# Will this change to a Trainium2 kernel pass its check?

The kernel runs 3 model parts in a row (retnet, t5enc, opt) on the 8 cores of one Trainium2 chip. It is written with Tile and Bass and kept as a source tree under src/, which a build step joins into one file. The check builds it, runs it in the instruction-level simulator with the race detector on, and compares the outputs with a reference. The source before the change passes.

## The change

~~~diff
--- a/src/opt/steps.py
+++ b/src/opt/steps.py
@@ -45,11 +45,14 @@
     L.net = Net(L.plan, L.block)
     make_plan(L)
     L.plan.trace(L.tc)
+def finish(L):
+    L.exchange.finish()
+    seen_by_sync(L.tc, L.exchange.counted, L.stream.counted)
 STEPS = {
     "tiles": lambda L: L.allocate(), "consts": state.constants, "late_consts": state.late_constants,
     "vectors": loads.load_vectors, "columns": state.turn_vectors,
     **{f"w_{key}": lambda L, key=key: L.w[key, 0].load_now() for key in "qkvo"},
-    "open": open_block, "close": lambda L: L.exchange.close(), "finish": lambda L: L.exchange.finish(),
+    "open": open_block, "close": lambda L: L.exchange.close(), "finish": finish,
     "table": lambda L: L.nc.scalar.preload_act_table_set("natural_log_exp_and_others"),
     "n": norm.normalize, "t": norm.turn_first, "plan": run_plan,
 }
--- a/src/schedule.py
+++ b/src/schedule.py
@@ -7,9 +7,9 @@
 from src.t5enc import plan as t5enc_plan
 from src.t5enc import steps as t5enc
 RETNET_TO_T5ENC = (
-    ("retnet", "hold"), ("t5enc", "load_attention"), ("retnet", "D1 D2 D3 D4 E5 close"),
-    ("t5enc", "gains x0 x1 x2 r0 k0,0 q0,0 k1,0 q1,0 x3"), ("retnet", "S0 S1 S2 S3"), ("t5enc", "x4 x5"),
-    ("retnet", "S4 S5"), ("t5enc", "load_out load_ffn r1 k0,1 open_first"),
+    ("retnet", "hold"), ("t5enc", "load_attention"), ("retnet", "D1 D2 D3 D4"), ("t5enc", "gains x0"),
+    ("retnet", "E5 close"), ("t5enc", "x1 x2 k0,0 r0 q0,0 k1,0 q1,0 x3"), ("retnet", "S0 S1 S2 S3"),
+    ("t5enc", "x4 x5"), ("retnet", "S4 S5"), ("t5enc", "load_out load_ffn k0,1 r1 open_first"),
 )
 keep_apart(
     retnet_plan.PLACES, "hr wdn wdn3 x1 x1_early hidT",
--- a/src/t5enc/plan.py
+++ b/src/t5enc/plan.py
@@ -33,5 +33,5 @@
         ("lo", 32, 2), ("ssown", 4 * HALF), ("ssall0", 4 * HALF), ("nmax", 32, 4), ("rsum", 32, 4)),
     within=(0, CONSTANTS),
 )
-SETS = {"acc": (7, 6), "turned": (4, 5), "down": (5, 6)}
+SETS = {"acc": (7, 6), "turned": (4, 5), "R": (3, 2), "down": (5, 6)}
 
--- a/src/t5enc/start.py
+++ b/src/t5enc/start.py
@@ -33,7 +33,7 @@
     ms = L.tile("ms", [P, TH], F32, slot=1)
     mean_square(nc, ms[:], L.ss[:, cols], EPS, 1.0)
     rsqrt_pow(nc, L.rstd[:, cols], ms[:], L.minus_half)
-    spread(L, split_rstd(L, L.rstd[:, cols], h), L.R[:, h * HALF : (h + 1) * HALF], "acc")
+    spread(L, split_rstd(L, L.rstd[:, cols], h), L.R[:, h * HALF : (h + 1) * HALF], "R")
 def split_rstd(L, rstd, slot=0):
     hi, lo = (L.tile(name, [P, TH], slot=slot) for name in ("hi", "lo"))
     split(L.nc, hi[:], lo[:], rstd)
~~~

## Review

The change touches finish in src/opt/steps.py, the order list in src/schedule.py, a new bank set R in src/t5enc/plan.py and its use in src/t5enc/start.py. How does the schedule chain the three kernels, and what does it keep apart?

~~~text
$ cat -n src/schedule.py | sed -n '1,39p'
1	from src.common.arena import banks_apart, keep_apart
2	from src.common.steps import run
3	from src.opt import plan as opt_plan
4	from src.opt import steps as opt
5	from src.retnet import plan as retnet_plan
6	from src.retnet import steps as retnet
7	from src.t5enc import plan as t5enc_plan
8	from src.t5enc import steps as t5enc
9	RETNET_TO_T5ENC = (
10	    ("retnet", "hold"), ("t5enc", "load_attention"), ("retnet", "D1 D2 D3 D4 E5 close"),
11	    ("t5enc", "gains x0 x1 x2 r0 k0,0 q0,0 k1,0 q1,0 x3"), ("retnet", "S0 S1 S2 S3"), ("t5enc", "x4 x5"),
12	    ("retnet", "S4 S5"), ("t5enc", "load_out load_ffn r1 k0,1 open_first"),
13	)
14	keep_apart(
15	    retnet_plan.PLACES, "hr wdn wdn3 x1 x1_early hidT",
16	    t5enc_plan.PLACES, "x xs xT wk wq wv Z kT qT v junk ones flip gv gv2 gT gT2 ms rstd hi lo")
17	banks_apart(retnet_plan.SETS, "out", t5enc_plan.SETS, "turned acc")
18	T5ENC_TO_OPT = (
19	    ("opt", "tiles vectors"), ("t5enc", t5enc.LAST), ("opt", "w_q w_k table columns0 columns1"),
20	    ("t5enc", "D0 D1 D2 hold_rows"), ("opt", "w_v w_o consts n0"), ("t5enc", "close"), ("opt", "open"),
21	    ("t5enc", "D3"), ("opt", "t0 n1"), ("t5enc", "D4"), ("opt", "t1 n2"), ("t5enc", "D5,0,2 D5,1,2"),
22	    ("opt", "t2 late_consts"),
23	)
24	keep_apart(
25	    t5enc_plan.PLACES, "hidall1 hidall1_last wd x1res yown late_rows more_rows last_rows", opt_plan.PLACES,
26	    "rows xn_full w0 h m mix hid stats res1 bias mask eps bn mv rstd first_gb first_gb32 vrow vcol own_gb own_gb32")
27	banks_apart(t5enc_plan.SETS, "down", opt_plan.SETS, "acc t")
28	ORDER = (
29	    ("retnet", "begin"), ("retnet", retnet.ATTENTION), ("retnet", retnet.FFN),
30	    ("t5enc", "tiles load_gains"), ("retnet", retnet.LAST),
31	    *RETNET_TO_T5ENC,
32	    ("t5enc", t5enc.ATTENTION), ("t5enc", t5enc.FFN),
33	    *T5ENC_TO_OPT,
34	    ("opt", "plan finish close"),
35	)
36	def trace(layers):
37	    steps = {"retnet": retnet.STEPS, "t5enc": t5enc.STEPS, "opt": opt.STEPS}
38	    for name, order in ORDER:
39	        run(layers[name], order, steps[name])
~~~

The change moves the spread of rstd in src/t5enc/start.py from set acc to set R. Which PSUM banks, engines and tiles does spread use?

~~~text
$ cat -n src/t5enc/start.py | sed -n '1,48p'
1	from src.common.consts import flipped_identity
2	from src.common.hw import D, F32, KT, OWN, P
3	from src.common.norms import mean_square, rsqrt_pow, split, square_sum
4	from src.common.pe import times_gains, turned, vector_columns
5	from src.t5enc.config import EPS, HALF, PAIRS, T, TH, TT
6	def start_tiles(L):
7	    nc = L.nc
8	    L.ones = L.tile("ones", [P, P])
9	    nc.vector.memset(L.ones[:], 1.0)
10	    L.flip = L.tile("flip", [P, P])
11	    flipped_identity(nc, L.flip, L.ones)
12	    L.xT = L.tile("xT", [P, KT, T])
13	    L.ss = L.tile("ms", [P, TT], F32, slot=0)
14	    L.R = L.tile("R", [P, T], F32)
15	    L.kT = L.tile("kT", [P, PAIRS, T])
16	    L.qT = L.tile("qT", [P, PAIRS, TT, P])
17	    L.v = L.tile("v", [P, TT, OWN])
18	    L.rstd = L.tile("rstd", [P, TT], F32)
19	def turn_gains(L):
20	    L.gT = vector_columns(L, "gT", L.gv, "acc")
21	    L.gT2 = vector_columns(L, "gT2", L.gv2, "acc")
22	def take(L, tt):
23	    nc, n = L.nc, KT // 2
24	    for part in range(2):
25	        pieces = [L.x[:, kt // 2, tt, kt % 2 * P : (kt % 2 + 1) * P] for kt in range(part * n, (part + 1) * n)]
26	        ps = turned(L, pieces, "turned")
27	        kts = slice(part * n, (part + 1) * n)
28	        times_gains(nc, L.xT[:, kts, tt * P : (tt + 1) * P], ps[:], L.gT[:, kts])
29	    junk = L.tile("junk", [P, D // OWN, OWN])
30	    square_sum(nc, junk[:], L.x[:, :, tt, :], L.ss[:, tt : tt + 1], D**-0.5)
31	def statistics(L, h):
32	    nc, cols = L.nc, slice(h * TH, (h + 1) * TH)
33	    ms = L.tile("ms", [P, TH], F32, slot=1)
34	    mean_square(nc, ms[:], L.ss[:, cols], EPS, 1.0)
35	    rsqrt_pow(nc, L.rstd[:, cols], ms[:], L.minus_half)
36	    spread(L, split_rstd(L, L.rstd[:, cols], h), L.R[:, h * HALF : (h + 1) * HALF], "acc")
37	def split_rstd(L, rstd, slot=0):
38	    hi, lo = (L.tile(name, [P, TH], slot=slot) for name in ("hi", "lo"))
39	    split(L.nc, hi[:], lo[:], rstd)
40	    return hi, lo
41	def spread(L, pair, out, bank):
42	    nc = L.nc
43	    ps = L.bank("R", [P, TH, P], F32, bank)
44	    for i in range(TH):
45	        for n, part in enumerate(pair):
46	            column = part[:, i : i + 1].broadcast_to([P, P])
47	            nc.tensor.matmul(ps[:, i, :], column, L.ident[:], start=n == 0, stop=n == 1)
48	    nc.scalar.copy(out, ps[:].rearrange("p a b -> p (a b)"))
~~~

Src/schedule.py line 8 imports src/t5enc/steps.py, where the step names r0, k0,0, x0 and open_first are likely defined. What does each reordered t5enc step do?

~~~text
$ cat -n src/t5enc/steps.py | sed -n '1,74p'
1	from src.common.handover import HandOver
2	from src.common.hw import CORES, F32, OWN, P
3	from src.common.program import Layer
4	from src.common.steps import Fillers
5	from src.t5enc import attention, ffn, loads, outproj, qkv, start
6	from src.t5enc.config import FT, HALF, PAIRS, T, TT
7	from src.t5enc.down import down, late_rows
8	from src.t5enc.plan import PLACES, SETS
9	ATTENTION = """
10	addk1,1 addv0 addv1 addv2 addv3 addv4 addv5 addq0,1
11	u0,3.2 u1,3.2 u2,4.2 u3,4.2 u4,1.8 u5 drain t4 mix0,0
12	addq1,1 n5 s6 b6 fill0.8 t5 e6 fill0.8 mix1,0 last_up
13	s7 b7 e7 n6 drain u8 u9
14	o0,0,0 o0,0,1 X0,0 u10 o0,1,0 o0,1,1 X0,1 u11 ss0,6 mix0,1 t10 n11
15	"""
16	FFN = """
17	gate0,0,0 gate0,1,0 t11 up0,0,0 mix1,1 up0,1,0 chain0,7 close
18	open_second gate0,0,1 load_down up0,0,1 gate0,1,1 up0,1,1 spread0,4 hid0,0 hid0,1
19	o1,0,0 o1,0,1 X1,0 o1,1,0 o1,1,1 X1,1 gate0,2,0 up0,2,0 ss1,4 close
20	open_hidden gate0,2,1 up0,2,1 hid0,2 gate0,3 up0,3 hid0,3 gate0,4 up0,4 hid0,4
21	gate1,0 chain1,7 up1,0 spread1,4 hid1,0 gate1,1 up1,1 hid1,1 gate1,2 up1,2 hid1,2 gate1,3 up1,3 hid1,3 close
22	"""
23	LAST = "open_rows gate1,4 up1,4 hid1,4 hold_hidden"
24	class T5Encoder(Layer):
25	    def __init__(self, program):
26	        super().__init__(program, "t5enc", 1, PLACES, SETS)
27	        self.fill = Fillers()
28	        self.PT, self.y1, self.sq, self.gu = {}, {}, {}, {}
29	    def inlet(self):
30	        self.x = self.tile("x", [P, CORES, TT, OWN])
31	        self.xs = self.tile("xs", [P, TT, OWN])
32	        return HandOver([self.x], lambda b: self.x[:, :, b, :], lambda b: self.xs[:, b, :])
33	def open_first(L):
34	    L.u = attention.units(L)
35	    L.mixown = L.tile("mix", [P, PAIRS, T])
36	    L.mixall = L.tiles("mixall", [P, PAIRS, CORES, HALF])
37	    L.x1g, L.x1res = (L.tile(name, [P, 2, T]) for name in ("x1g", "x1res"))
38	    L.x1all = [L.tile("x1all0", [P, 2, CORES, HALF])]
39	    L.ssall = [L.tile("ssall0", [CORES, 2, HALF])]
40	    L.exchange.open([*L.mixall, L.x1all[0], L.ssall[0]], sems=7)
41	def open_second(L):
42	    L.Rh = L.tile("Rh", [P, T], F32)
43	    places = [[("hidall0", j) for j in range(FT)], [("hidall1", j) for j in range(FT - 1)] + [("hidall1_last", 0)]]
44	    L.hidall = [[L.tile(name, [P, CORES, HALF], slot=j) for name, j in half] for half in places]
45	    L.x1all.append(L.tile("x1all1", [P, 2, CORES, HALF]))
46	    L.ssall.append(L.tile("ssall1", [CORES, 2, HALF]))
47	    L.hidden_block = L.exchange.open([*L.hidall[0][:2], L.x1all[1], L.ssall[1]], sems=5)
48	def open_hidden(L):
49	    L.hidden_block = L.exchange.open(L.hidall[0][2:] + L.hidall[1], sems=8, stream="hidden")
50	def open_rows(L):
51	    L.rows_block = L.exchange.open([*L.next.tiles, *late_rows(L)], sems=7, stream="rows")
52	def now(L, chunks):
53	    for _, emit in chunks:
54	        emit()
55	STEPS = {
56	    "open_first": open_first, "open_second": open_second, "open_hidden": open_hidden, "open_rows": open_rows,
57	    "close": lambda L: L.exchange.close(),
58	    "tiles": start.start_tiles, "load_gains": loads.load_gains, "load_attention": loads.load_attention,
59	    "load_out": loads.load_output_weights, "load_ffn": loads.load_ffn, "last_up": loads.load_last_up,
60	    "load_down": loads.load_down,
61	    "gains": start.turn_gains, "x": start.take, "r": start.statistics,
62	    "k": lambda L, pair, h: now(L, qkv.project_kq(L, "k", pair, h)),
63	    "q": lambda L, pair, h: now(L, qkv.project_kq(L, "q", pair, h)),
64	    "addk": lambda L, pair, h: L.fill.add(qkv.project_kq(L, "k", pair, h)),
65	    "addq": lambda L, pair, h: L.fill.add(qkv.project_kq(L, "q", pair, h)),
66	    "addv": lambda L, tt: L.fill.add(qkv.project_v(L, tt)),
67	    "fill": lambda L, budget: L.fill.run(budget), "drain": lambda L: L.fill.drain(),
68	    "u": attention.unit_step, "s": lambda L, i: L.u[i].scores(), "b": lambda L, i: L.u[i].bias_max(),
69	    "e": lambda L, i: L.u[i].exp(), "n": lambda L, i: L.u[i].normalize(), "t": lambda L, i: L.u[i].transpose(),
70	    "mix": attention.mix, "o": outproj.project_mix, "X": outproj.finish_x1, "ss": outproj.square_sums,
71	    "chain": outproj.rstd_chain, "spread": outproj.rstd_spread,
72	    "gate": ffn.gate, "up": ffn.up, "hid": ffn.hidden, "D": down,
73	    "hold_hidden": lambda L: L.stream.hold(L.hidden_rows), "hold_rows": lambda L: L.stream.hold(L.next.arrival),
74	}
~~~

src/t5enc/steps.py lines 61 to 63 showed r as start.statistics, which fills L.R, and k as qkv.project_kq run at once. The new order puts k0,0 before r0 and k0,1 before r1, so an unwritten R is the first hazard. Does project_kq read L.R?

~~~text
$ cat -n src/t5enc/qkv.py | sed -n '1,20p'
1	from src.common.hw import ALU, KT, OWN, P
2	from src.common.pe import Sum, times_rows
3	from src.t5enc.config import HALF, TH
4	def project_kq(L, which, pair, h):
5	    weights = {"k": L.wk, "q": L.wq}[which]
6	    evacuate = {"k": _evacuate_k, "q": _evacuate_q}[which]
7	    cols = slice(h * HALF, (h + 1) * HALF)
8	    mine = slice(pair * P, (pair + 1) * P)
9	    total = Sum(L, which, [P, HALF], KT, lambda kt: (weights[:, kt, mine], L.xT[:, kt, cols]), "acc")
10	    return total.chunks(4, 0.79, lambda ps: evacuate(L, ps, pair, h))
11	def _evacuate_k(L, ps, pair, h):
12	    cols = slice(h * HALF, (h + 1) * HALF)
13	    L.nc.vector.tensor_tensor(out=L.kT[:, pair, cols], in0=ps[:], in1=L.R[:, cols], op=ALU.mult)
14	def _evacuate_q(L, ps, pair, h):
15	    L.nc.vector.scalar_tensor_tensor(
16	        out=L.qT[:, pair, h * TH : (h + 1) * TH, ::-1], in0=ps[:].rearrange("p (a b) -> p a b", b=P), scalar=0.125,
17	        in1=L.R[:, h * HALF : (h + 1) * HALF].rearrange("p (a b) -> p a b", b=P), op0=ALU.mult, op1=ALU.mult)
18	def project_v(L, tt):
19	    total = Sum(L, "v", [P, OWN], KT, lambda kt: (L.xT[:, kt, tt * P : (tt + 1) * P], L.wv[:, kt, :]), "acc")
20	    return total.chunks(4, 0.52, lambda ps: times_rows(L.nc, L.v[:, tt, :], ps[:], L.rstd[:, tt : tt + 1]))
~~~

The change sets banks 3 and 2 for R, while src/schedule.py line 17 passes only turned and acc to banks_apart, and names retnet_plan.SETS with out among its sets. Second hazard: retnet and t5enc sharing PSUM banks. Which PSUM banks does each retnet set hold?

~~~text
$ cat -n src/retnet/plan.py | sed -n '1,40p'
1	from src.common.arena import lay, plan
2	from src.common.floor import CONSTANTS, R1, R3, R7
3	from src.common.hw import CORES, KT, OWN, P
4	from src.retnet.config import DK, DV, FIRST, H, LATER_WORDS, NB, NE, NJ, X1_WORDS
5	BLOCK_T = 2 * KT * P
6	MIX = 2 * H * NE * P
7	X1 = 2 * CORES * X1_WORDS
8	VALUES = 81920
9	TURNED = VALUES + 3 * X1
10	PROJ = TURNED + 24672
11	LATE = R7 - 5952
12	SCALARS = "bn mv ve negm rstd shift ss2 mse2 rs2".split()
13	PLACES = plan(
14	    lay(R1, ("own_rows", 1056), ("ones", 2 * P), ("ga8", 2 * OWN)),
15	    lay(R1 + 2048, ("xown", 2 * LATER_WORDS)),
16	    lay(R1 + 3 * MIX,
17	        ("xr", 3 * CORES * OWN * 2), ("cs", 2 * NB * P, 2), ("gap", 4 * NB * P), ("zero", 1024), ("squares", 1024)),
18	    lay(R1, ("mr", MIX, NB)),
19	    lay(R3, ("wo", 2 * H * NE * OWN), ("wup", 2 * CORES * NJ * DV)),
20	    lay(VALUES, ("V", 2 * DV, NB), ("qk", 8 * P, NB)),
21	    lay(VALUES, ("x1r", X1, 3)),
22	    lay(TURNED, ("xT", BLOCK_T, len(FIRST)), ("xall", 2 * CORES * LATER_WORDS)),
23	    lay(TURNED, ("wdn", BLOCK_T, 3)),
24	    lay(TURNED + 4 * BLOCK_T + 2048, ("x1", 4 * OWN, NB - 2)),
25	    lay(PROJ,
26	        ("wq", 2 * KT * DK), ("wk", 2 * KT * DK), ("wv", 2 * KT * DV), ("wg", 2 * KT * DV),
27	        ("turn", 2 * NB * P, 2), ("rope", 8 * P, 4)),
28	    lay(PROJ, ("hr", MIX, NB), ("x1r5", X1), ("hid", 2 * DV, 2)),
29	    lay(LATE,
30	        ("pT", 2 * NB * P, 2), ("mixg", 2 * DV, 2), *((name, 32, 2) for name in SCALARS),
31	        ("gaT", 64), ("own_cols", 32), ("sums", 64), ("ss", 32), ("ss_later", 32), ("mse", 32)),
32	    lay(R7, ("x1r_early", X1, 2), ("xs", 2 * NB * OWN), ("wdn3", BLOCK_T), ("x1_early", 4 * OWN, 2)),
33	    lay(R7 + 17472, ("fade", 4 * NB * P), ("sg", 2 * DV, 3)),
34	    lay(R7 + 17472, ("hidT", 2 * DV, NB)),
35	    lay(R7 + 23616,
36	        ("mixT", 2 * DV, 4), ("x1s", 2 * X1_WORDS, 3), ("x1b", 2 * OWN, 2), ("x1junk", 2 * OWN),
37	        ("rs", 32), ("rv", 32), ("leps", 32), ("mse16", 32)),
38	    within=(0, CONSTANTS),
39	)
40	SETS = {"any": tuple(range(8)), "out": (0, 1, 2, 3)}
~~~

Line 13 of src/t5enc/qkv.py showed that evacuating k multiplies by L.R, so k0,0 ahead of r0 may read an unwritten R; R (3, 2) also overlaps retnet out (0 to 3). In src/common/pe.py, does chunks emit the evacuation within its last chunk, or later?

~~~text
$ cat -n src/common/pe.py | sed -n '1,68p'
1	from src.common.hw import ACT, ALU, BF, F32, P
2	def accumulate(nc, out, pairs, first=True, last=True):
3	    pairs = list(pairs)
4	    for i, (weights, moving) in enumerate(pairs):
5	        one = nc.tensor.matmul(out, weights, moving, start=first and i == 0, stop=last and i == len(pairs) - 1)
6	    return one
7	def product(layer, name, shape, pairs, at="any"):
8	    ps = layer.bank(name, shape, F32, at)
9	    layer.last_mm = accumulate(layer.nc, ps[:], pairs)
10	    return ps
11	class Sum:
12	    def __init__(self, layer, name, shape, n, pair, at="any", ends=True):
13	        self.layer, self.bank = layer, lambda: layer.bank(name, shape, F32, at)
14	        self.n, self.pair, self.ends = n, pair, ends
15	        self.done, self.ps = 0, None
16	    def open(self):
17	        if self.ps is None:
18	            self.ps = self.bank()
19	        return self.ps
20	    def run(self, count=None):
21	        self.open()
22	        end = self.n if count is None else self.done + count
23	        pairs = map(self.pair, range(self.done, end))
24	        one = accumulate(self.layer.nc, self.ps[:], pairs, self.done == 0, self.ends and end == self.n)
25	        self.done, self.layer.last_mm = end, one
26	        return one
27	    def chunks(self, count, cost, finish):
28	        def emit():
29	            self.run(count)
30	            if self.done == self.n:
31	                finish(self.ps)
32	        return [(cost, emit)] * (self.n // count)
33	def warm_up(nc, out, zeros, n):
34	    for _ in range(n):
35	        nc.tensor.matmul(out, zeros[:, 0:P], zeros[:], start=True, stop=True)
36	def turn(nc, out, pieces, ident):
37	    for i, src in enumerate(pieces):
38	        n, m = src.shape
39	        one = nc.tensor.transpose(out[0:m, i, 0:n], src, ident[0:n, 0:n])
40	    return one
41	def turned(layer, pieces, at="any"):
42	    ps = layer.bank("turned", [P, len(pieces), P], BF, at)
43	    turn(layer.nc, ps, pieces, layer.ident)
44	    return ps
45	def columns_of(rows, n):
46	    return [rows[:, j::n] for j in range(n)]
47	def vector_columns(layer, name, rows, at):
48	    pieces = [rows[:]] if rows.shape[0] > 1 else columns_of(rows, rows.shape[1] // P)
49	    n = max(rows.shape[0], len(pieces))
50	    ps = layer.bank(name, [P, n, 2] if len(pieces) > 1 else [P, 1, n], BF, at)
51	    out = layer.tile(name, [P, n], F32)
52	    if len(pieces) > 1:
53	        for i, src in enumerate(pieces):
54	            layer.nc.tensor.transpose(ps[:, i, 0:1], src, layer.ident[0:1, 0:1])
55	        layer.nc.vector.tensor_copy(out[:], ps[:, :, 0])
56	    else:
57	        layer.nc.tensor.transpose(ps[:, 0, :], pieces[0], layer.ident[0:n, 0:n])
58	        layer.nc.vector.tensor_copy(out[:], ps[:, 0, :])
59	    return out
60	def times_gains(nc, out, ps, gains):
61	    shape = [P, ps.shape[1], ps.shape[2]]
62	    return nc.vector.tensor_tensor(out=out, in0=ps, in1=gains.unsqueeze(2).to_broadcast(shape), op=ALU.mult)
63	def gains_and_bias(nc, out, ps, gain, bias, on_act=False):
64	    if on_act:
65	        return nc.scalar.activation(out, ps, ACT.Identity, bias=bias, scale=gain)
66	    return nc.vector.tensor_scalar(out, ps, gain, bias, ALU.mult, ALU.add)
67	def times_rows(nc, out, ps, factor, function=ACT.Copy):
68	    return nc.scalar.activation(out, ps, function, scale=factor)
~~~

Src/t5enc/start.py line 14 allocates R in start_tiles and line 36 passes its half to spread. Which lines of src/ write, read or allocate a tile named L.R, so that any write ahead of k0,0 shows?

~~~text
$ grep -rnE 'L\.R\b|"R"|\bspread\(|memset' src
src/retnet/start.py:11:    nc.vector.memset(L.zero[:], 0.0)
src/retnet/start.py:13:    nc.gpsimd.memset(L.ones[:], 1.0)
src/common/consts.py:7:    nc.gpsimd.memset(tile[:], 0.0)
src/common/consts.py:25:        nc.gpsimd.memset(self.minus_half[:], -0.5)
src/opt/sums.py:6:def spread(L, key, layer, c, sums, opened, closed, res, biased):
src/opt/mlp.py:39:    return spread(L, "d", layer, c, sums, opened, closed, L.res[0][c], biased)
src/opt/state.py:59:        nc.gpsimd.memset(stats[:], 0.0)
src/opt/state.py:60:    nc.gpsimd.memset(L.mask[:], 0.0)
src/opt/state.py:62:    nc.vector.memset(L.eps[:], EPS)
src/opt/state.py:65:        L.nc.gpsimd.memset(stat[:], 0.0)
src/opt/outproj.py:15:    arrived, own = spread(L, "o", layer, c, sums, done, list(done.values()), L.res[1][c], prev)
src/t5enc/start.py:9:    nc.vector.memset(L.ones[:], 1.0)
src/t5enc/start.py:14:    L.R = L.tile("R", [P, T], F32)
src/t5enc/start.py:36:    spread(L, split_rstd(L, L.rstd[:, cols], h), L.R[:, h * HALF : (h + 1) * HALF], "acc")
src/t5enc/start.py:41:def spread(L, pair, out, bank):
src/t5enc/start.py:43:    ps = L.bank("R", [P, TH, P], F32, bank)
src/t5enc/plan.py:26:    lay(OWNED, ("xs", 2 * TT * OWN), ("x1res", 4 * T), ("mix", 2 * PAIRS * T), ("x1g", 4 * T), ("R", 4 * T)),
src/t5enc/outproj.py:44:    spread(L, L.second_pair, L.Rh[:, half * HALF : (half + 1) * HALF], bank)
src/t5enc/qkv.py:13:    L.nc.vector.tensor_tensor(out=L.kT[:, pair, cols], in0=ps[:], in1=L.R[:, cols], op=ALU.mult)
src/t5enc/qkv.py:17:        in1=L.R[:, h * HALF : (h + 1) * HALF].rearrange("p (a b) -> p a b", b=P), op0=ALU.mult, op1=ALU.mult)
~~~

Src/common/pe.py lines 27 to 32 run finish inside the last chunk, and the grep shows spread in src/t5enc/start.py line 36 as the writer of L.R, so k0,0 reads R first. Unwritten read: which lines of lib/concourse speak of an uninitialized or unwritten tile, at build or in the simulator?

~~~text
$ grep -rnE '[Uu]ninit|unwritten|never written|before (it is|being) written|not been written|read before|no writer|without (a )?writ' lib/concourse
(library or docs, not printed)
~~~

Docs/ may state the rule on reads. Unwritten read: which lines of docs/ say what happens when a tile is read before any write, at build or in simulation?

~~~text
$ grep -rnE '[Uu]ninit|unwritten|never written|before .*writ|NaN|poison|stale' docs
(library or docs, not printed)
~~~

The grep in lib/concourse/bass_interp_rust.pyi pointed to lines 453 to 465 for the test of unwritten reads. Unwritten read: what does that stub say the test raises on, and is it on by default?

~~~text
$ cat -n lib/concourse/bass_interp_rust.pyi | sed -n '440,480p'
(library or docs, not printed)
~~~

The stub showed that the simulator's default test raises on unwritten bytes or another tensor's. The docs grep pointed to docs/trainium-docs/programming-models/02-tile.md line 63, on tiles that share bytes. What does the page say around it of a tile's first write?

~~~text
$ cat -n docs/trainium-docs/programming-models/02-tile.md | sed -n '44,96p'
(library or docs, not printed)
~~~

The schedule puts t5enc tiles, which allocate R, before retnet's LAST steps. Order hazard: does run in src/common/steps.py emit names strictly in list order, so that k0,0 is emitted ahead of r0?

~~~text
$ cat -n src/common/steps.py | sed -n '1,26p'
1	import re
2	def parse(word):
3	    name, numbers = re.fullmatch(r"([A-Za-z_]+)([\d.,]*)", word).groups()
4	    return name, [float(n) if "." in n else int(n) for n in numbers.split(",") if n]
5	def run(layer, order, steps):
6	    for word in order.split():
7	        name, numbers = parse(word)
8	        steps[name](layer, *numbers)
9	def chain(*steps):
10	    def each(layer, *numbers):
11	        for step in steps:
12	            step(layer, *numbers)
13	    return each
14	class Fillers:
15	    def __init__(self):
16	        self.queue = []
17	    def add(self, chunks):
18	        self.queue.extend(chunks)
19	    def run(self, budget):
20	        while self.queue and budget > 0.2:
21	            cost, emit = self.queue.pop(0)
22	            emit()
23	            budget -= cost
24	    def drain(self):
25	        self.run(1e9)
26	        assert not self.queue
~~~

Src/common/steps.py lines 5 to 8 emit in list order, so k0,0 reads R ahead of r0. The stub defaults the test of unwritten reads to on. Does the changed kernel stop at that unwritten read of R?

## Verdict

1. The change puts k0,0 ahead of r0, and k0,1 ahead of r1. src/common/steps.py lines 5 to 8 emit words in list order.
2. Sum.chunks (src/common/pe.py 27 to 32) calls finish in its last chunk, and all chunks are emitted by now. So k0,0 emits _evacuate_k, a vector multiply reading L.R[:, 0:HALF] (src/t5enc/qkv.py 13).
3. The grep for L.R over src/ shows its allocation (src/t5enc/start.py 14) and one write, through spread in statistics (line 36, copy in line 48). Before, r0 preceded k0,0 and the write ordered the read. Now the read is traced first and the write after it.
4. The simulator's default test raises on unwritten bytes or another tensor's. This risk weighs most and likely fires as a bad read. A build refusal or cycle instead stays open.
5. Banks: R (3, 2) meets retnet out (0 to 3), outside banks_apart; for tiles placed with offset=, the Tile page has the first write wait for the last use of the tiles that were written earlier on the same bytes, so likely only delay.

Forecast: bad read.

## The check

~~~text
tile_stack_retnet_t5enc_opt.py: 50 modules, 2330 lines
E   concourse.bass_interp.WorkerFailure: Worker process crashed during simulation: 1 (exit code 1), 4 (exit code 1), 5 (exit code 1), 6 (exit code 1), 7 (exit code 1)
E   Worker 1 raised RuntimeError: Attempt to read data for sbuf tensor R_252_1800 (id: 203) accessed memory that's potentially conflicting with
E     - hidT_277_1907 (debug: Some(OpDebugInfo(OpDebugInfoData { op_name: None, tensorizer_id: None, filename: Some("tile_stack_retnet_t5enc_opt.py"), lineno: Some(83), bass_funcname: Some("common_arena__Window.tile"), kernel_name: Some("test_tile_stack_retnet_t5enc_opt:timed_kernel"), 
E     - hidT_284_1941 (debug: Some(OpDebugInfo(OpDebugInfoData { op_name: None, tensorizer_id: None, filename: Some("tile_stack_retnet_t5enc_opt.py"), lineno: Some(83), bass_funcname: Some("common_arena__Window.tile"), kernel_name: Some("test_tile_stack_retnet_t5enc_opt:timed_kernel"), 
E    [len(self.mem_ids) = 709]
E   caused by RuntimeError: in instruction I-2335: OpDebugInfo(OpDebugInfoData { op_name: None, tensorizer_id: None, filename: Some("tile_stack_retnet_t5enc_opt.py"), lineno: Some(2187), bass_funcname: Some("t5enc_qkv___evacuate_k"), kernel_name: Some("test_tile_stack_retnet_t5enc_opt:timed_kernel"), 
E   (The other workers' errors are in this exception's `raised`, and on stderr.)
1 failed
~~~

## Finding the cause

The answer is yes: the run stopped in _evacuate_k, whose read of R met bytes of hidT. The change also moves x0 ahead of E5 and close. In src/common/handover.py, which lines deal with the arrival of a block of x?

~~~text
$ cat -n src/common/handover.py | sed -n '1,15p'
1	from src.common.hw import OWN, P
2	class HandOver:
3	    def __init__(self, tiles, landing, own):
4	        self.tiles, self.landing, self.own = tiles, landing, own
5	        self.arrival = None
6	    def give(self, block, b, c0=0, c1=OWN):
7	        self.arrival = block.gather((self.landing(b)[:, :, c0:c1], self.own(b)[:, c0:c1]), tracked=True)
8	class Output:
9	    def __init__(self, nc, ids, out):
10	        self.nc, self.ids, self.out = nc, ids, out
11	    def store(self, block, src, c0=0, c1=OWN, engine="sync"):
12	        rows = self.out[block * P : (block + 1) * P, :].rearrange("t (r d) -> t r d", d=OWN)
13	        self.copy(rows[:, :, c0:c1], src, engine)
14	    def copy(self, dst, src, engine="sync"):
15	        getattr(self.nc, engine).dma_start(out=dst, in_=src, cond=self.ids.rank(engine) == 0)
~~~

Src/common/handover.py line 7 hands each block of x to gather; the finish step still needs L.stream.counted, which no printed line defines. What does src/common/stream.py count?

~~~text
$ cat -n src/common/stream.py | sed -n '1,63p'
1	from contextlib import contextmanager
2	from itertools import groupby
3	from typing import NamedTuple
4	from src.common.order import after_all
5	LANES = {"bulk": 12, "paced": 3, "pool": 2}
6	LANDED = 16
7	class Load(NamedTuple):
8	    name: str
9	    tile: object
10	    out: object
11	    src: object
12	    queue: str = "sync"
13	class Pieces:
14	    def __init__(self, tiles=None):
15	        self.tiles = tiles or {}
16	    def __getitem__(self, k):
17	        first = max(n for n in self.tiles if n <= k)
18	        return self.tiles[first][:, k - first]
19	class Batch:
20	    def __init__(self, stream, lane, done):
21	        self.stream, self.lane, self.done = stream, lane, done
22	        self.counts, self.landed = {}, {}
23	    def issue(self, load):
24	        queue = getattr(self.stream.nc, load.queue)
25	        sem = self.stream.next_semaphore("pool" if load.queue == "gpsimd" else self.lane)
26	        count = self.counts.get(sem, 0)
27	        if count:
28	            queue.wait_ge(sem, count)
29	        queue.dma_start(out=load.out, in_=load.src).then_inc(sem, LANDED)
30	        self.counts[sem] = count + LANDED
31	        self.landed[load.name] = sem, self.counts[sem]
32	        self.done.setdefault(self.landed[load.name], []).extend([] if load.tile is None else [load.tile])
33	    def wait(self, engine, name):
34	        engine.wait_ge(*self.landed[name])
35	class Stream:
36	    def __init__(self, tc):
37	        self.tc, self.nc = tc, tc.nc
38	        self.rings = {lane: [tc.alloc_semaphore(f"{lane}{i}") for i in range(n)] for lane, n in LANES.items()}
39	        self.turns = dict.fromkeys(LANES, 0)
40	        self.held, self.counted = [], {}
41	    def hold(self, *instructions):
42	        self.held += instructions
43	    def next_semaphore(self, lane):
44	        ring, turn = self.rings[lane], self.turns[lane]
45	        self.turns[lane] += 1
46	        return ring[turn % len(ring)]
47	    @contextmanager
48	    def section(self, name, done=None, lane="bulk"):
49	        done = {} if done is None else done
50	        with self.tc.tile_critical(name=name, done=done) as marker:
51	            batch = Batch(self, lane, done)
52	            batch.marker = marker
53	            yield batch
54	        self.counted |= dict.fromkeys((sem.num for sem in batch.counts), marker)
55	    def load(self, *loads, lane="bulk", after=()):
56	        for _, group in groupby(loads, key=lambda one: id(one.tile)):
57	            group = list(group)
58	            with self.section(f"load_{group[0].name}", lane=lane) as batch:
59	                for one in group:
60	                    batch.issue(one)
61	            held, self.held, after = [*after, *self.held], [], ()
62	            after_all(self.tc, batch.marker, held, "held back for the exchanges beside it")
63	        return batch.marker
~~~

Src/common/steps.py lines 14 to 26 hold the filler queue, which can run part of a sum ahead of r0 and the last chunk after it. Where does src/ use L.fill, so that the queue's state before t5enc's first words shows?

~~~text
$ grep -rnE '\.fill\b|Fillers|drain' src
src/common/steps.py:14:class Fillers:
src/common/steps.py:24:    def drain(self):
src/t5enc/steps.py:4:from src.common.steps import Fillers
src/t5enc/steps.py:11:u0,3.2 u1,3.2 u2,4.2 u3,4.2 u4,1.8 u5 drain t4 mix0,0
src/t5enc/steps.py:13:s7 b7 e7 n6 drain u8 u9
src/t5enc/steps.py:27:        self.fill = Fillers()
src/t5enc/steps.py:64:    "addk": lambda L, pair, h: L.fill.add(qkv.project_kq(L, "k", pair, h)),
src/t5enc/steps.py:65:    "addq": lambda L, pair, h: L.fill.add(qkv.project_kq(L, "q", pair, h)),
src/t5enc/steps.py:66:    "addv": lambda L, tt: L.fill.add(qkv.project_v(L, tt)),
src/t5enc/steps.py:67:    "fill": lambda L, budget: L.fill.run(budget), "drain": lambda L: L.fill.drain(),
src/t5enc/attention.py:61:    L.fill.run(budget)
~~~

The check's output named hidT as the tensor whose bytes R met, and R in src/t5enc/plan.py line 26 is outside keep_apart. What are the lines of RETNET_TO_T5ENC in the changed schedule?

~~~text
$ cat -n src/schedule.py | sed -n '9,17p'
9	RETNET_TO_T5ENC = (
10	    ("retnet", "hold"), ("t5enc", "load_attention"), ("retnet", "D1 D2 D3 D4"), ("t5enc", "gains x0"),
11	    ("retnet", "E5 close"), ("t5enc", "x1 x2 k0,0 r0 q0,0 k1,0 q1,0 x3"), ("retnet", "S0 S1 S2 S3"),
12	    ("t5enc", "x4 x5"), ("retnet", "S4 S5"), ("t5enc", "load_out load_ffn k0,1 r1 open_first"),
13	)
14	keep_apart(
15	    retnet_plan.PLACES, "hr wdn wdn3 x1 x1_early hidT",
16	    t5enc_plan.PLACES, "x xs xT wk wq wv Z kT qT v junk ones flip gv gv2 gT gT2 ms rstd hi lo")
17	banks_apart(retnet_plan.SETS, "out", t5enc_plan.SETS, "turned acc")
~~~

Src/schedule.py lines 10 to 12 hold the changed words, and the printed order has no filler word ahead of t5enc.ATTENTION; HandOver.give hands the block of x to gather, and stream.py line 40 has counted. Does running three of the four chunks before r0 and the last after it cure the read?

The message names a read of R in _evacuate_k that met bytes last written through two hidT tiles. src/t5enc/qkv.py line 13 multiplies by L.R[:, cols], and the one write of L.R in src/ is the spread called in src/t5enc/start.py line 36 by statistics. src/schedule.py lines 11 and 12 of the change put k0,0 ahead of r0 and k0,1 ahead of r1. src/common/pe.py lines 27 to 32 emit the evacuation in the last of 16 / 4 = 4 chunks, so it was traced before R was written, and no printed line makes it wait for that later write. Hence the bytes still held retnet's hidT. Line 11 holds the first such read in the order traced; line 12 repeats the fault for the second half.

~~~diff
--- a/src/schedule.py
+++ b/src/schedule.py
@@ -8,8 +8,8 @@
 from src.t5enc import steps as t5enc
 RETNET_TO_T5ENC = (
     ("retnet", "hold"), ("t5enc", "load_attention"), ("retnet", "D1 D2 D3 D4"), ("t5enc", "gains x0"),
-    ("retnet", "E5 close"), ("t5enc", "x1 x2 k0,0 r0 q0,0 k1,0 q1,0 x3"), ("retnet", "S0 S1 S2 S3"),
-    ("t5enc", "x4 x5"), ("retnet", "S4 S5"), ("t5enc", "load_out load_ffn k0,1 r1 open_first"),
+    ("retnet", "E5 close"), ("t5enc", "x1 x2 addk0,0 fill2.4 r0 drain q0,0 k1,0 q1,0 x3"), ("retnet", "S0 S1 S2 S3"),
+    ("t5enc", "x4 x5"), ("retnet", "S4 S5"), ("t5enc", "load_out load_ffn addk0,1 fill2.4 r1 drain open_first"),
 )
 keep_apart(
     retnet_plan.PLACES, "hr wdn wdn3 x1 x1_early hidT",
~~~

The check likely passes. A budget of 2.4 runs three chunks at 0.79 and leaves 0.03, so r0 and r1 are traced ahead of the chunk that evacuates k. Spread keeps banks 3 and 2, apart from the open sum in acc. The new finish step, which the stopped run did not settle, is the likeliest remaining risk.

~~~text
tile_stack_retnet_t5enc_opt.py: 50 modules, 2330 lines
Relative error of output 0 in the simulator: 4.518e-03
Relative error of output 1 in the simulator: 6.231e-03
Relative error of output 2 in the simulator: 7.882e-03
1 passed
~~~

## Why

In the changed src/schedule.py, k0,0 stood ahead of r0 and k0,1 ahead of r1. The last chunk of each runs _evacuate_k, which multiplies by L.R (src/t5enc/qkv.py line 13), while statistics writes L.R through spread (src/t5enc/start.py line 36). So each read was traced ahead of the write of its half. The failed run names a read of R in _evacuate_k and two hidT tiles as the conflict. The patch changed both orders, so the runs do not test k0,1 ahead of r1 alone. With r0 and r1 placed ahead of the last chunk, the check passed, with finish and banks 3 and 2 kept.

Evacuating k before its half of R was written failed, while the orders that wrote that half first passed, in the patch even with three chunks of k ahead.

Read before the verdict: src/schedule.py:1-39, src/t5enc/start.py:1-48, src/t5enc/steps.py:1-74, src/t5enc/qkv.py:1-20, src/retnet/plan.py:1-40, src/common/pe.py:1-68, lib/concourse/bass_interp_rust.pyi:440-480, docs/trainium-docs/programming-models/02-tile.md:44-96, src/common/steps.py:1-26.
